# Will this change to a Trainium2 kernel pass its check?

The kernel runs 3 model parts in a row (falcon3, mt5d, qwen306) on the 8 cores of one Trainium2 chip. It is written with Tile and Bass and kept as a source tree under src/, which a build step joins into one file. The check builds it, runs it in the instruction-level simulator with the race detector on, and compares the outputs with a reference. The source before the change passes.

## The change

~~~diff
--- a/src/schedule.py
+++ b/src/schedule.py
@@ -53,18 +53,17 @@
             load.gate_up(k, group)
         load.down(k)
         ffn.finish(k)
+        down.first(k)
+        down.product(k, (4, 5))
         k.G.wait(p.down_in[7])
     memory.send(k)
-    with Section(k):
-        k.w.hold_for(k.m.ck_all, k.m.cv_all)
-        m_load.first(k)
-        down.first(k)
-        down.product(k, (4, 5))
     down.send(k, 0, 6)
 def mt5d(k):
     p = k.m
     with Section(k):
         tables(k, LN_EXP)
+        k.w.hold_for(p.ck_all, p.cv_all)
+        m_load.first(k)
         k.w.hold_for(k.f.part_in)
         m_load.second(k)
         down.product(k, range(6, 13))
~~~

## Review

The diff removes the Section that held hold_for, m_load.first, down.first and down.product, and moves those calls into neighbouring Sections of src/schedule.py. What does the schedule file look like around these Sections, and which modules supply memory, m_load, down and Section?

~~~text
$ cat -n src/schedule.py | sed -n '1,80p'
1	from src.common.consts import Consts
2	from src.common.exchange import Exchange
3	from src.common.kernel import Kernel
4	from src.common.lines import Section
5	from src.common.norms import Columns
6	from src.falcon3 import attention, down, ffn, front, load, plan, reduce, wo
7	from src.mt5d import attention as m_attention, cross, ffn as m_ffn, load as m_load, memory, out, plan as m_plan, qkv, reduce as m_reduce
8	from src.qwen306 import attention as q_attention, cache, ffn as q_ffn, load as q_load, plan as q_plan, qkv as q_qkv
9	LN_EXP, SILU, GELU = "natural_log_exp_and_others", "silu_and_others", "gelu_apprx_tanh_and_others"
10	def tables(k, name):
11	    k.act.preload_act_table_set(name)
12	def falcon3(k):
13	    p = k.f
14	    with Section(k):
15	        tables(k, LN_EXP)
16	        k.rank = k.pe.partition_id()
17	        load.x(k)
18	        load.gain(k)
19	        k.c.make(k)
20	        load.turn_rows(k)
21	        k.c.load(k)
22	        k.c.load_core(k)
23	        load.qkv(k)
24	        load.wo(k)
25	        load.gate_up(k, 0)
26	        m_load.memory(k)
27	        k.c.make_rest(k)
28	        front.run(k, attention.start)
29	        front.own_x(k)
30	        attention.first(k)
31	        k.section.uses("PVAG", *k.c.all)
32	    attention.send(k, 0)
33	    with Section(k):
34	        attention.second(k)
35	    attention.send(k, 1)
36	    with Section(k):
37	        memory.turn(k)
38	        memory.project(k)
39	    for t in range(2):
40	        with Section(k):
41	            wo.run(k, t)
42	        wo.send(k, t)
43	    with Section(k):
44	        wo.squares(k)
45	        wo.residual(k)
46	    wo.send_squares(k)
47	    wo.send_residual(k)
48	    with Section(k):
49	        k.w.hold_for(p.x1_all[1])
50	        ffn.start(k)
51	        tables(k, SILU)
52	        for group in (1, 2, 3):
53	            load.gate_up(k, group)
54	        load.down(k)
55	        ffn.finish(k)
56	        k.G.wait(p.down_in[7])
57	    memory.send(k)
58	    with Section(k):
59	        k.w.hold_for(k.m.ck_all, k.m.cv_all)
60	        m_load.first(k)
61	        down.first(k)
62	        down.product(k, (4, 5))
63	    down.send(k, 0, 6)
64	def mt5d(k):
65	    p = k.m
66	    with Section(k):
67	        tables(k, LN_EXP)
68	        k.w.hold_for(k.f.part_in)
69	        m_load.second(k)
70	        down.product(k, range(6, 13))
71	        qkv.begin(k, reduce.add_up(k, 0, 6, 4, k.V))
72	        qkv.mask(k)
73	        down.product(k, (13,))
74	        h = p.norm.end(k.bank[5], p.h[:])
75	        down.product(k, (14, 15))
76	        qkv.keys_values(k, h)
77	        k.section.uses("P", p.h)
78	    qkv.send(k)
79	    down.send(k, 6, 16)
80	    memory.tail(k)
~~~

Lines 48 to 70 show memory.send between the FFN Section and the removed one; down.first now precedes memory.send, while hold_for and m_load.first now follow down.send at line 63. What does Section do at entry and exit, and what does uses record?

~~~text
$ cat -n src/common/lines.py | sed -n '1,80p'
1	class Counter:
2	    def __init__(self, k, name):
3	        self.sem, self.n, self.base = k.tc.alloc_semaphore(name), 0, 0
4	        k.counters.append(self)
5	    def up(self, ins, by=1):
6	        ins.then_inc(self.sem, by)
7	        self.n += by
8	        return self, self.n
9	class Line(Counter):
10	    def __init__(self, k, eng, name):
11	        super().__init__(k, name)
12	        self.eng, self.seen, self.name = eng, {}, name
13	    def wait(self, *marks):
14	        for m in marks:
15	            if m is None:
16	                continue
17	            who, n = m
18	            if n > who.base and n > self.seen.get(who, 0):
19	                self.eng.wait_ge(who.sem, n - who.base)
20	                self.seen[who] = n
21	class Section:
22	    def __init__(self, k):
23	        self.k, self.done, self.rest = k, {}, {}
24	    def __enter__(self):
25	        for c in self.k.counters:
26	            c.base = c.n
27	        self.body = self.k.tc.tile_critical(done=self.done)
28	        self.body.__enter__()
29	        self.k.section = self
30	        return self
31	    def finish(self, mark, *tensors):
32	        who, n = mark
33	        self.done.setdefault((who.sem, n - who.base), []).extend(t[:] for t in tensors)
34	    def uses(self, engines, *tensors):
35	        for t in tensors:
36	            self.rest.setdefault(id(t), (t, set()))[1].update(engines)
37	    def __exit__(self, *exc):
38	        if exc[0] is None:
39	            for c in self.k.counters:
40	                if c.n > c.base:
41	                    self.finish((c, c.n))
42	            for t, engines in self.rest.values():
43	                lines = [getattr(self.k, e) for e in engines]
44	                lines = [c for c in lines if c.n > c.base]
45	                assert lines, f"no engine of {engines} has a mark here: {t.name}"
46	                for c in lines:
47	                    self.finish((c, c.n), t)
48	        self.k.section = None
49	        return self.body.__exit__(*exc)
~~~

Section opens a tile_critical, sets every counter's base to its n, and at exit records final counts in done; Line.wait drops marks not above the base, so marks from earlier Sections give no wait. What do down.first, down.product and down.send read, wait for and release?

~~~text
$ cat -n src/falcon3/down.py | sed -n '1,80p'
1	from src.common.tokens import pairs
2	def move(k, i, b, full):
3	    p = k.f
4	    line, copy = (k.V, k.dve.tensor_copy) if i % 2 else (k.A, k.act.copy)
5	    line.wait(full)
6	    for at, n in ((0, 24), (24, 8)):
7	        src = b[:, 8 * at:8 * at + 8 * n].rearrange("p (s n) -> p s n", s=8)
8	        last = copy(p.part[:, :, 32 * i + at:32 * i + at + n], src)
9	    p.bank_free[i % 4] = line.up(last)
10	def matmul(k, i, j):
11	    p = k.f
12	    k.P.wait(p.hid_in[j], p.down_in[j])
13	    return k.pe.matmul(k.bank[i % 4][:, 0:256], p.down[:, j, pairs(i)], p.hid[:, j, :], start=j == 0, stop=j == 7)
14	def first(k):
15	    p = k.f
16	    k.P.wait(*(p.bank_free[i] for i in range(4)))
17	    for j in range(8):
18	        for i in range(4):
19	            mm = matmul(k, i, j)
20	            if j == 7:
21	                move(k, i, k.bank[i], k.P.up(mm))
22	    k.section.uses("P", p.down)
23	    k.section.uses("VA", p.part)
24	def product(k, tiles):
25	    p = k.f
26	    for i in tiles:
27	        k.P.wait(p.bank_free[i % 4])
28	        for j in range(8):
29	            mm = matmul(k, i, j)
30	        move(k, i, k.bank[i % 4], k.P.up(mm))
31	    k.section.uses("P", p.down, p.hid)
32	    k.section.uses("VA", p.part)
33	    for i in tiles:
34	        k.section.uses("V" if i % 2 else "A", k.bank[i % 4])
35	def send(k, lo, hi, block=False):
36	    p = k.f
37	    k.x.scatter(p.part_in[:, :, 32 * lo:32 * hi], p.part[:, :, 32 * lo:32 * hi], "R p S f -> S p R f", block)
~~~

Line.wait gives no wait for marks from before a Section's entry. down.matmul waits on hid_in and down_in, and first waits on four bank_free marks. In the changed kernel these marks are above the base, so Line.wait no longer drops them on that ground. What sets bank_free and hid_in, on which lines, and which banks does the FFN leave in use?

~~~text
$ cat -n src/falcon3/ffn.py | sed -n '1,80p'
1	from src.common import norms
2	from src.common.kernel import ACT, ALU
3	from src.falcon3.config import DIM
4	def factor_columns(k):
5	    p = k.f
6	    b = k.bank[7]
7	    for t in range(2):
8	        mm = k.pe.matmul(b[:, 256 + t:257 + t], p.ssq_all[:, 128 * t:128 * t + 128], k.c.ones_f[0:8, 0:1], start=True, stop=True)
9	    p.factors_in = norms.rsqrt(k, p.small[:, 12:14], b[:, 256:258], DIM, k.P.up(mm))
10	def factor_rows(k):
11	    p, rows = k.f, []
12	    for t in range(2):
13	        k.P.wait(*rows)
14	        rows.append(norms.across(k, p.rbc[:, 128 * t:128 * t + 128], p.small[:, 12 + t:13 + t], p.diag2, k.bank[7], t, p.factors_in))
15	    return rows
16	def gate_up(k, m, t, group):
17	    p = k.f
18	    for i, w in enumerate((p.gate, p.up)):
19	        out = k.bank[m][:, 256 * i + 128 * t:256 * i + 128 * t + 128]
20	        for j in range(4 * group, 4 * group + 4):
21	            mm = k.pe.matmul(out, w[:, j, 128 * m:128 * m + 128], p.x1_all[t][:, j // 2, 128 * (j % 2):128 * (j % 2) + 128],
22	                             start=i == 0 and j == 0 and t == 0, stop=j == 15, skip_group_check=True)
23	    return mm
24	def unit(k, m, full):
25	    p = k.f
26	    g, act = p.glu[m % 2], p.act[m % 2]
27	    last = p.hid_in[m - 2] if m >= 2 else None
28	    k.V.wait(full, *p.rows, last)
29	    scaled = k.V.up(k.dve.tensor_tensor(g[:], k.bank[m][:].rearrange("p (i n) -> p i n", i=2),
30	                                        p.rbc[:].unsqueeze(1).to_broadcast([128, 2, 256]), ALU.mult))
31	    k.A.wait(scaled, last)
32	    p.bank_free[m] = scaled
33	    return k.A.up(k.act.activation(act[:], g[:, 0, :], ACT.Silu))
34	def close(k, m, act_in):
35	    p = k.f
36	    k.V.wait(act_in)
37	    return k.V.up(k.dve.tensor_tensor(p.hid[:, m, :], p.act[m % 2][:], p.glu[m % 2][:, 1, :], ALU.mult))
38	def start(k):
39	    p = k.f
40	    p.hid_in, p.bank_free = [], {}
41	    k.P.wait(*p.ffn_in[0])
42	    for t in range(2):
43	        for m in range(7):
44	            mm = gate_up(k, m, t, 0)
45	            if t == 1 and m == 0:
46	                p.started = k.P.up(mm)
47	    factor_columns(k)
48	def finish(k):
49	    p, acts = k.f, []
50	    for group in (1, 2, 3):
51	        k.P.wait(*p.ffn_in[group])
52	        for m in range(8):
53	            if group == 1 and m == 7:
54	                p.rows = factor_rows(k)
55	                k.P.wait(*p.rows)
56	                for t in range(2):
57	                    gate_up(k, 7, t, 0)
58	            gate_up(k, m, 0, group)
59	            mm = gate_up(k, m, 1, group)
60	            if group == 3:
61	                acts.append(unit(k, m, k.P.up(mm)))
62	                if m:
63	                    p.hid_in.append(close(k, m - 1, acts[m - 1]))
64	    p.hid_in.append(close(k, 7, acts[7]))
65	    k.section.uses("P", p.gate, p.up, *p.x1_all, p.ssq_all, p.diag2, p.hid, k.c.ones_f)
66	    k.section.uses("VA", p.small, p.rbc, *p.glu, *p.act, *k.bank, k.c.ident_f, k.c.eps)
~~~

The matmuls in down take their weights from p.down, loaded by load.down in the same Section. What do load.gate_up and load.down issue, and on which queues?

~~~text
$ cat -n src/falcon3/load.py | sed -n '1,80p'
1	def x(k):
2	    p = k.f
3	    src = k.ins["falcon3_x"].rearrange("(t p) d -> p t d", p=128)
4	    p.x_in = [k.w.load(p.x_rows, p.x_rows[:, t, :], src[:, t, :]) for t in range(2)]
5	def paired(k, tensor, name, lo, hi):
6	    src = k.ins[name].rearrange("(c p m) n -> p c (m n)", p=128, m=2)
7	    dst = tensor[:].rearrange("p (c m) n -> p c (m n)", m=2)
8	    return k.w.load(tensor, dst[:, lo:hi], src[:, lo:hi])
9	def qkv(k):
10	    p = k.f
11	    p.w_in = {"q": [], "k": [], "v": []}
12	    for names in ("qk", "v"):
13	        for h in range(2):
14	            for n in names:
15	                w = getattr(p, "w" + n)
16	                src = k.ins["falcon3_w_" + n].rearrange("(p kt) n -> p kt n", kt=16)
17	                p.w_in[n].append(k.w.load(w, w[:, 8 * h:8 * h + 8, :], src[:, 8 * h:8 * h + 8, :]))
18	def gain(k):
19	    p, b = k.f, k.batch[0]
20	    b.load(p.gain_raw, p.gain_raw[:], k.ins["falcon3_g_a"].rearrange("(p kt) -> p kt", p=128))
21	    k.V.wait(b.close())
22	    p.gain_in = k.V.up(k.dve.tensor_copy(p.gain[:], p.gain_raw[:]))
23	    k.section.uses("VA", p.gain, p.gain_raw)
24	def turn_rows(k):
25	    p, b = k.f, k.batch[1]
26	    for dst, name in ((p.cos_rows, "falcon3_cos"), (p.sin_rows, "falcon3_sin")):
27	        b.load(dst, dst[:], k.ins[name].rearrange("(p t) d -> p t d", t=2))
28	def wo(k):
29	    for h in range(2):
30	        paired(k, k.f.wo, "falcon3_w_o", 4 * h, 4 * h + 4)
31	def gate_up(k, group, which="gate up"):
32	    p = k.f
33	    for n in which.split():
34	        p.ffn_in.setdefault(group, []).append(paired(k, getattr(p, n), "falcon3_w_" + n, 2 * group, 2 * group + 2))
35	def down(k):
36	    src = k.ins["falcon3_w_down"].rearrange("(k p) n -> p k n", p=128)
37	    k.f.down_in = [k.w.load(k.f.down, k.f.down[:, j, :], src[:, j, :]) for j in range(8)]
~~~

The hold_for call moves past down.send and names ck_all and cv_all before part_in is named. Where in src is hold_for defined and called, and which objects have it?

~~~text
$ grep -rnE 'hold_for|part_in|ck_all|cv_all' src
src/schedule.py:49:        k.w.hold_for(p.x1_all[1])
src/schedule.py:59:        k.w.hold_for(k.m.ck_all, k.m.cv_all)
src/schedule.py:68:        k.w.hold_for(k.f.part_in)
src/schedule.py:82:        k.w.hold_for(*p.v_all)
src/schedule.py:102:        k.w.hold_for(p.h_all)
src/schedule.py:115:        k.w.hold_for(k.m.next_in)
src/schedule.py:155:    into = (*f.mix_all, *f.x1_all, f.ssq_all, f.x1_own, f.part_in, m.k_all, *m.v_all, m.ck_all, m.cv_all, m.h_all, m.part_in, m.next_in, q.sum1, q.sum2)
src/common/stream.py:17:    def hold_for(self, *tensors):
src/mt5d/reduce.py:7:    k.V.wait(added(k, b, lambda s: p.part_in[:, s, :], 144))
src/mt5d/reduce.py:16:    k.section.uses("P", p.part_in, p.y1T, c.ident)
src/mt5d/cross.py:53:    k.section.uses("P", p.q, p.ck_all, p.cv_all, p.cv_tail, *p.cp, *p.cpT, p.mix, k.c.ident)
src/mt5d/plan.py:16:        self.ck_all = D.take("m_ck_all", [128, 8, 480], BF16, (F_FFN, M_CROSS))
src/mt5d/plan.py:17:        self.cv_all = D.take("m_cv_all", [128, 8, 384], BF16, (F_FFN, M_CROSS))
src/mt5d/plan.py:30:        self.part_in = B.take("m_part_in", [128, 8, 144], BF16, (M_FFN, Q_ATT))
src/mt5d/memory.py:35:    k.x.gather(p.ck_all[:], p.ck[:].rearrange("p m n -> p (m n)"), "R p f -> S p R f")
src/mt5d/memory.py:36:    k.x.gather(p.cv_all[:], p.cv[:], "R p f -> S p R f")
src/mt5d/memory.py:44:    return k.m.ck_all[64 * i:64 * i + 64, 4 * a:4 * a + 4, 160 * j + lo:160 * j + hi]
src/mt5d/memory.py:48:    return k.m.cv_all[:, 4 * (h // 6) + tile, 64 * (h % 6):64 * (h % 6) + 64]
src/mt5d/ffn.py:43:    k.x.scatter(p.part_in[:], p.part[:].rearrange("p s i n -> p s (i n)"), "R p S f -> S p R f")
src/falcon3/down.py:37:    k.x.scatter(p.part_in[:, :, 32 * lo:32 * hi], p.part[:, :, 32 * lo:32 * hi], "R p S f -> S p R f", block)
src/falcon3/reduce.py:7:        k.pe.matmul(b[:, 0:n], c.ident[:], p.part_in[:, s, 32 * lo:32 * hi], start=s == 0, stop=False)
src/falcon3/reduce.py:12:    k.section.uses("P", p.part_in, p.x1_own, c.ident)
src/falcon3/plan.py:19:        self.part_in = a.region("E", 0).take("f_part_in", [128, 8, 512], BF16, (F_DOWN, M_SELF))
~~~

unit sets bank_free to the VectorE mark after scaling bank m and finish appends the mark that close returns to hid_in, so down.first waits on real marks in the merged Section. hold_for is at src/common/stream.py:17. What do hold_for and load do: do they block a queue until named tensors are written, and does load use rotating semaphores?

~~~text
$ cat -n src/common/stream.py | sed -n '1,80p'
1	from src.common.lines import Counter
2	DEPTH = 4
3	class Stream:
4	    def __init__(self, k):
5	        self.k, self.line = k, k.S
6	        self.slots = [Counter(k, f"w{i}") for i in range(DEPTH)]
7	        self.i = 0
8	    def load(self, tensor, dst, src):
9	        slot = self.slots[self.i % DEPTH]
10	        self.i += 1
11	        self.line.wait((slot, slot.n))
12	        mark = slot.up(self.line.eng.dma_start(out=dst, in_=src), 16)
13	        self.k.section.finish(mark, tensor)
14	        return mark
15	    def hold(self, *marks):
16	        self.line.wait(*marks)
17	    def hold_for(self, *tensors):
18	        sp = self.line.eng
19	        sp.keepalive_nop([sp.lower_ap(t[:]) for t in tensors])
20	        self.k.section.uses("P", *tensors)
21	class Batch:
22	    def __init__(self, k, name):
23	        self.k, self.count, self.tensors = k, Counter(k, name), {}
24	    def load(self, tensor, dst, src):
25	        self.count.up(self.k.act.dma_start(out=dst, in_=src), 16)
26	        self.tensors[id(tensor)] = tensor
27	    def close(self):
28	        mark = (self.count, self.count.n)
29	        self.k.section.finish(mark, *self.tensors.values())
30	        return mark
~~~

src/falcon3/plan.py:19 places part_in in region E over F_DOWN to M_SELF. The change moves down.first into the Section with the FFN. Where and for which stages are part, down, hid, act, glu, small and rbc placed?

~~~text
$ cat -n src/falcon3/plan.py | sed -n '1,70p'
1	from src.common.arena import BF16, F32
2	from src.common.stages import F_ATT, F_DOWN, F_DOWN2, F_FFN, F_FFN2, F_FRONT, F_WO, F_WO2, M_QKV, M_SELF
3	EARLY = (F_FRONT, F_FRONT)
4	class Plan:
5	    def __init__(self, a):
6	        self.ffn_in = {}
7	        A = a.region("A")
8	        self.x_rows = A.take("f_x_rows", [128, 2, 2048], BF16, EARLY)
9	        self.xT = A.take("f_xT", [128, 16, 256], BF16, EARLY)
10	        self.wq, self.wk, self.wv = (A.take(f"f_w{n}", [128, 16, 256], BF16, EARLY) for n in "qkv")
11	        self.wo = A.take("f_wo", [128, 16, 256], BF16, (F_FRONT, F_WO2))
12	        self.gate, self.up = (a.region(f"B{i}").take(f"f_{n}", [128, 16, 1024], BF16, (F_FRONT, F_FFN)) for i, n in enumerate(("gate", "up")))
13	        self.down = a.region("C").take("f_down", [128, 8, 2048], BF16, (F_FRONT, M_QKV))
14	        E = a.region("E")
15	        self.mix_all = [E.take(f"f_mix_all{t}", [128, 8, 256], BF16, (F_ATT, F_WO2)) for t in range(2)]
16	        self.x1_all = [E.take(f"f_x1_all{t}", [128, 8, 256], BF16, (F_WO, F_FFN2)) for t in range(2)]
17	        self.x1_own = E.take("f_x1_own", [128, 8, 64], BF16, (F_WO2, M_SELF))
18	        self.ssq_all = E.take("f_ssq_all", [8, 256], F32, (F_WO, F_FFN))
19	        self.part_in = a.region("E", 0).take("f_part_in", [128, 8, 512], BF16, (F_DOWN, M_SELF))
20	        self.part = a.region("E", 8).take("f_part", [128, 8, 512], BF16, (F_DOWN, M_QKV))
21	        self.junk = a.region("E", 8).take("f_junk", [128, 2048], BF16, EARLY)
22	        S = a.region("S", 0, 8)
23	        self.q, self.k, self.v = (S.take(f"f_{n}", [128, 2, 256], BF16, (F_FRONT, F_ATT)) for n in "qkv")
24	        self.mix = [S.take(f"f_mix{t}", [128, 256], BF16, (F_ATT, F_WO2)) for t in range(2)]
25	        self.x_ownT = S.take("f_x_ownT", [128, 2, 256], BF16, (F_FRONT, F_WO2))
26	        self.rbc = S.take("f_rbc", [128, 256], F32, (F_FRONT, F_FFN2))
27	        self.small = S.take("f_small", [128, 16], F32, (F_FRONT, F_FFN))
28	        F = a.region("S", 8, 9)
29	        self.t1, self.t2 = (F.take(f"f_t{i}", [128, 2, 256], F32, EARLY) for i in (1, 2))
30	        self.cos, self.sin = (F.take(f"f_{n}", [128, 256], F32, EARLY) for n in ("cos", "sin"))
31	        self.cos_rows, self.sin_rows = (F.take(f"f_{n}_rows", [128, 2, 128], BF16, EARLY) for n in ("cos", "sin"))
32	        self.diag = F.take("f_diag", [128, 2, 128], F32, EARLY)
33	        self.gain, self.gain_raw = F.take("f_gain", [128, 16], F32, EARLY), F.take("f_gain_raw", [128, 16], BF16, EARLY)
34	        W = a.region("S", 8, 8)
35	        self.x1f = [W.take(f"f_x1f{t}", [128, 2, 128], F32, (F_WO, F_FFN)) for t in range(2)]
36	        self.x1g = [W.take(f"f_x1g{t}", [128, 256], BF16, (F_WO, F_FFN)) for t in range(2)]
37	        self.sq = [W.take(f"f_sq{t}", [128, 256], BF16, (F_WO, F_WO2)) for t in range(2)]
38	        self.x1b = W.take("f_x1b", [128, 8, 64], BF16, (F_WO, F_FFN))
39	        self.ssq = W.take("f_ssq", [1, 256], F32, (F_WO, F_FFN))
40	        self.diag2 = W.take("f_diag2", [128, 2, 128], F32, (F_WO, F_FFN))
41	        T = a.region("S", 17, 4)
42	        self.s = [T.take(f"f_s{t}", [128, 256], F32, (F_ATT, F_ATT)) for t in range(2)]
43	        self.p = [T.take(f"f_p{t}", [128, 256], BF16, (F_ATT, F_ATT)) for t in range(2)]
44	        self.pT = [T.take(f"f_pT{t}", [128, 2, 128], BF16, (F_ATT, F_ATT)) for t in range(2)]
45	        self.hid = a.region("S", 0).take("f_hid", [128, 8, 256], BF16, (F_FFN, M_QKV))
46	        self.act = [a.region("S", 4 + 3 * t).take(f"f_act{t}", [128, 256], F32, (F_FFN, F_FFN2)) for t in range(2)]
47	        self.glu = [a.region("S", 16 + 2 * t).take(f"f_glu{t}", [128, 2, 256], F32, (F_FFN, F_FFN2)) for t in range(2)]
48	        Y = a.region("S", 8, 5)
49	        self.y0T = Y.take("f_y0T", [128, 16, 32], BF16, (F_DOWN, M_SELF))
50	        self.y0r = Y.take("f_y0r", [32, 2048], BF16, (F_DOWN, M_SELF))
~~~

f_part is placed in region E at 8 from F_DOWN, while x1_all in E lives to F_FFN2. Likely overlap: the merged Section writes part and reads x1_all. hold_for is a keepalive nop on S without a mark. How does Arena turn offsets and lives into memory?

~~~text
$ cat -n src/common/arena.py | sed -n '1,60p'
1	from concourse import mybir
2	KIB = 1024
3	REGIONS = {"K": 7, "A": 48, "B0": 32, "B1": 32, "C": 32, "D": 15, "E": 18, "S": 21, "X": 2.5}
4	F32, BF16 = mybir.dt.float32, mybir.dt.bfloat16
5	SIZE = {F32: 4, BF16: 2}
6	def row_bytes(shape, dtype):
7	    size = SIZE[dtype]
8	    for n in shape[1:]:
9	        size *= n
10	    return size
11	class Arena:
12	    def __init__(self, nc):
13	        self.nc, self.total = nc, int(sum(REGIONS.values()) * KIB)
14	        self.base = -(-nc._sbuf_addr_for_side(None) // 32) * 32
15	        self.slab = nc.alloc_sbuf_tensor("slab", [128, self.total], mybir.dt.uint8)
16	        self.taken = []
17	        self.bank = [nc.alloc_psum_tensor(f"bank{i}", [128, 512], F32) for i in range(8)]
18	    def place(self, name, shape, dtype, at, live):
19	        end = at + row_bytes(shape, dtype)
20	        assert at % 32 == 0 and end <= self.total, (name, at, end)
21	        for other, lo, hi, span in self.taken:
22	            apart = at >= hi or end <= lo or live[0] > span[1] or span[0] > live[1]
23	            assert apart, f"{name} {at}..{end} {live} meets {other} {lo}..{hi} {span}"
24	        self.taken.append((name, at, end, live))
25	        return self.nc.alloc_sbuf_tensor_at(name, list(shape), dtype, offset=self.base + at)
26	    def region(self, name, at=0.0, size=None):
27	        names = list(REGIONS)
28	        start = int(sum(REGIONS[n] for n in names[:names.index(name)]) * KIB)
29	        end = start + int(REGIONS[name] * KIB)
30	        at = start + int(at * KIB)
31	        return Region(self, at, end if size is None else at + int(size * KIB))
32	class Region:
33	    def __init__(self, arena, at, end):
34	        self.arena, self.at, self.end = arena, at, end
35	    def take(self, name, shape, dtype, live):
36	        t = self.arena.place(name, shape, dtype, self.at, live)
37	        self.at += -(-row_bytes(shape, dtype) // 32) * 32
38	        assert self.at <= self.end, f"{name}: region over by {self.at - self.end}"
39	        return t
~~~

Arena places by fixed offsets, checks alignment and ends, and lets placements share bytes if their stage lives are apart; E gives x1_all offsets 8192 to 16384, exactly those of f_part at 8 KiB. Section enters k.tc.tile_critical with a done map. Which pages in docs describe done and criticals?

~~~text
$ grep -rnE 'tile_critical|done=|wait_inc|acquire|tc\.collective' docs
(library or docs, not printed)
~~~

The grep pointed to docs/trainium-docs/programming-models/02-tile.md lines 118 to 160 for criticals. In a Section with done, what does each engine wait for and on which instruction?

~~~text
$ cat -n docs/trainium-docs/programming-models/02-tile.md | sed -n '116,166p'
(library or docs, not printed)
~~~

With done, Tile has a body instruction wait for earlier work on its own tensors and leaves order inside the body to the kernel; Section lists the counters that rose in it. Which src lines touch x1_all, bank_free, hid_in or down_in besides those printed?

~~~text
$ grep -rnE 'x1_all|bank_free|hid_in|down_in|p\.part\b|f\.part\b|\.started|w_in\["w[kvq]"\]' src
src/schedule.py:49:        k.w.hold_for(p.x1_all[1])
src/schedule.py:56:        k.G.wait(p.down_in[7])
src/schedule.py:127:        q_ffn.parts(k, p.wo, p.mix, 2, 2, p.part[0], p.mix_in, p.w_in["wo"])
src/schedule.py:128:    q_ffn.send(k, p.sum1, p.part[0])
src/schedule.py:139:        q_ffn.parts(k, p.down, p.hid, 3, 2, p.part[1], hid, p.w_in["down"])
src/schedule.py:141:    q_ffn.send(k, p.sum2, p.part[1])
src/schedule.py:155:    into = (*f.mix_all, *f.x1_all, f.ssq_all, f.x1_own, f.part_in, m.k_all, *m.v_all, m.ck_all, m.cv_all, m.h_all, m.part_in, m.next_in, q.sum1, q.sum2)
src/qwen306/plan.py:40:        self.part = [E.take(f"q_part{i}", [128, 128], BF16, live) for i in range(2)]
src/qwen306/qkv.py:21:    k.P.wait(h, *p.w_in["wq"], *p.w_in["wk"], *p.w_in["wv"])
src/mt5d/plan.py:56:        self.part = E.take("m_part", [128, 8, 6, 24], BF16, (M_FFN, Q_ATT))
src/mt5d/ffn.py:34:            part = k.act.copy(p.part[:, :, 2 * u + i, :], both[:, i])
src/mt5d/ffn.py:37:    k.section.finish(part, p.part)
src/mt5d/ffn.py:43:    k.x.scatter(p.part_in[:], p.part[:].rearrange("p s i n -> p s (i n)"), "R p S f -> S p R f")
src/mt5d/qkv.py:16:    k.P.wait(h, *p.w_in["wk"])
src/mt5d/qkv.py:22:        k.P.wait(*p.w_in["wv"])
src/falcon3/down.py:8:        last = copy(p.part[:, :, 32 * i + at:32 * i + at + n], src)
src/falcon3/down.py:9:    p.bank_free[i % 4] = line.up(last)
src/falcon3/down.py:12:    k.P.wait(p.hid_in[j], p.down_in[j])
src/falcon3/down.py:16:    k.P.wait(*(p.bank_free[i] for i in range(4)))
src/falcon3/down.py:23:    k.section.uses("VA", p.part)
src/falcon3/down.py:27:        k.P.wait(p.bank_free[i % 4])
src/falcon3/down.py:32:    k.section.uses("VA", p.part)
src/falcon3/down.py:37:    k.x.scatter(p.part_in[:, :, 32 * lo:32 * hi], p.part[:, :, 32 * lo:32 * hi], "R p S f -> S p R f", block)
src/falcon3/plan.py:16:        self.x1_all = [E.take(f"f_x1_all{t}", [128, 8, 256], BF16, (F_WO, F_FFN2)) for t in range(2)]
src/falcon3/plan.py:20:        self.part = a.region("E", 8).take("f_part", [128, 8, 512], BF16, (F_DOWN, M_QKV))
src/falcon3/ffn.py:21:            mm = k.pe.matmul(out, w[:, j, 128 * m:128 * m + 128], p.x1_all[t][:, j // 2, 128 * (j % 2):128 * (j % 2) + 128],
src/falcon3/ffn.py:27:    last = p.hid_in[m - 2] if m >= 2 else None
src/falcon3/ffn.py:32:    p.bank_free[m] = scaled
src/falcon3/ffn.py:40:    p.hid_in, p.bank_free = [], {}
src/falcon3/ffn.py:46:                p.started = k.P.up(mm)
src/falcon3/ffn.py:63:                    p.hid_in.append(close(k, m - 1, acts[m - 1]))
src/falcon3/ffn.py:64:    p.hid_in.append(close(k, 7, acts[7]))
src/falcon3/ffn.py:65:    k.section.uses("P", p.gate, p.up, *p.x1_all, p.ssq_all, p.diag2, p.hid, k.c.ones_f)
src/falcon3/load.py:37:    k.f.down_in = [k.w.load(k.f.down, k.f.down[:, j, :], src[:, j, :]) for j in range(8)]
src/falcon3/wo.py:46:    k.x.gather(k.f.x1_all[t][:], k.f.x1g[t][:], "R p f -> S p R f")
~~~

The grep over src shows x1_all read at ffn.py:21 and named by schedule.py:49. Does the changed kernel pass?

## Verdict

1. The change runs down.first and product (4, 5) in the FFN Section; hold_for(ck_all, cv_all) and m_load.first go to the next Section. The old Section edge made Tile order these accesses; inside a body marks must (lines.py:18).
2. Heaviest risk: f_part shares E bytes 8192 to 16384 with x1_all (plan.py:15-20; 8*256*2 = 4096 each) and Tile orders no aliases inside a body. move waits for P's mark of a later matmul (down.py:5, 21), and P issues it behind the gate_up reads (ffn.py:21). The S nop precedes the group loads that P awaits (ffn.py:51). Closed.
3. hid, down and banks 0 to 3: down.py:12 and 16 wait on hid_in, down_in and bank_free, now marks above the base (ffn.py:32, 63-64). Closed.
4. Blocking: S waits for ck_all, then part_in. memory.send and down.send precede that Section.
5. Next Section: ffn.py:65-66 lists all banks, hid and act; down.py lists part and down. Open: whether the old Section drained; likely harmless.

Forecast: passes.

## The check

~~~text
tile_stack_falcon3_mt5d_qwen306.py: 40 modules, 1625 lines
Relative error of output 0 in the simulator: 4.502e-03
Relative error of output 1 in the simulator: 7.182e-03
Relative error of output 2 in the simulator: 7.093e-03
1 passed
~~~

## What the pass rests on

The check passed with relative errors of 4.502e-03, 7.182e-03 and 7.093e-03, so the forecast holds, and whether the old Section drained was not shown. The hid_in wait at down.py:12 was dropped by Line.wait before the change and is real now for blocks 2 to 7. Does the kernel fail once that wait alone is gone?

down.first reads f_hid in the body that writes it, and Tile puts no waits between the instructions of one body. The wait on hid_in[j] at down.py:12 makes P follow V's close of column block j. The bank_free waits at line 16 reach only unit(3), which itself waited for hid_in[1] (ffn.py:27-28), so blocks 2 to 7 lose their order against V's writes. down_in is a load on S and orders nothing on V. The race detector should report f_hid between V's write and P's read, likely even if the timing leaves the bytes right.

~~~diff
--- a/src/falcon3/down.py
+++ b/src/falcon3/down.py
@@ -9,7 +9,7 @@
     p.bank_free[i % 4] = line.up(last)
 def matmul(k, i, j):
     p = k.f
-    k.P.wait(p.hid_in[j], p.down_in[j])
+    k.P.wait(p.down_in[j])
     return k.pe.matmul(k.bank[i % 4][:, 0:256], p.down[:, j, pairs(i)], p.hid[:, j, :], start=j == 0, stop=j == 7)
 def first(k):
     p = k.f
~~~

Data race: the build should succeed and the simulator should stop with RaceCondition on f_hid, between a vector write from ffn.py line 37 and a matmul read from down.py line 13.

~~~text
tile_stack_falcon3_mt5d_qwen306.py: 40 modules, 1625 lines
E   concourse.bass_interp.WorkerRaceCondition: Worker process crashed during simulation: 1 (exit code 1), 2 (exit code 1), 3 (exit code 1), 4 (exit code 1), 5 (exit code 1), 6 (exit code 1), 7 (exit code 1), 8 (exit code 1)
E   Worker 1 raised bass_rust.RaceCondition: Single-core race (core 0)
E   READ(timed_kernel/f_hid_157) without proper synchronization with prior op WRITE(timed_kernel/f_hid_157) which is DVE instruction #55, but this READ is only synchronized with DVE instructions through #54.
E   Prior Instruction I-1402 : DVE TensorTensor wait:S[act]>=29 out=[dt.bfloat16@timed_kernel/f_hid_157_set+512:[[2048, 128], [1, 256]]] in=[dt.float32@timed_kernel/f_act0_158_set:[[256, 128], [1, 256]], dt.float32@timed_kernel/f_glu0_160_set+256:[[512, 128], [1, 256]]] op=AluOpType.mult  update:S[dve]++1 layer=timed_kernel
E   Current Instruction I-1512 :  PE Matmult wait:S[w0]>=112 out=[dt.float32@bank0_set:[[512, 128], [1, 256]]] in=[dt.bfloat16@timed_kernel/f_hid_157_set+512:[[2048, 128], [1, 256]], dt.bfloat16@timed_kernel/f_down_115_set+4096:[[16384, 128], [2, 128]]] start_tensor_calc=False stop_tensor_calc=False tile_size=(128, 128) tile_position=(0, 0)  layer=timed_kernel
E   Prior WRITE AP: PhysicalAccessPattern(ap=[[2048, 128], [1, 256]], offset=512, dtype=dt.bfloat16, dynamic_ap_info=None, memref='timed_kernel/f_hid_157', memsetref='timed_kernel/f_hid_157_set', shape_register=None, bass_ap=None)
E   Current READ AP: PhysicalAccessPattern(ap=[[2048, 128], [1, 256]], offset=512, dtype=dt.bfloat16, dynamic_ap_info=None, memref='timed_kernel/f_hid_157', memsetref='timed_kernel/f_hid_157_set', shape_register=None, bass_ap=None)
E   Shadow view of prior WRITE:274
E   Shadow view of current READ:274
E   Prior Instruction Traceback:
E     File "test_sim_stack_falcon3_mt5d_qwen306.py", line 1161, in test_tile_stack_falcon3_mt5d_qwen306
E       _rtest()
E     File "test_sim_stack_falcon3_mt5d_qwen306.py", line 867, in test_tile_stack_falcon3_mt5d_qwen306
E       _ret = tile_stack_falcon3_mt5d_qwen306_kernel(tc, ins, outs)
E     File "src/main.py:6, in tile_stack_falcon3_mt5d_qwen306_kernel
E       schedule__run(tc, ins, outs)
E     File "src/schedule.py:157, in schedule__run
E       schedule__falcon3(k)
E     File "src/schedule.py:55, in schedule__falcon3
E       falcon3_ffn__finish(k)
E     File "src/falcon3/ffn.py:63, in falcon3_ffn__finish
E       p.hid_in.append(falcon3_ffn__close(k, m - 1, acts[m - 1]))
E     File "src/falcon3/ffn.py:37, in falcon3_ffn__close
E       return k.V.up(k.dve.tensor_tensor(p.hid[:, m, :], p.act[m % 2][:], p.glu[m % 2][:, 1, :], common_kernel__ALU.mult))
E   Current Instruction Traceback:
E     File "test_sim_stack_falcon3_mt5d_qwen306.py", line 1161, in test_tile_stack_falcon3_mt5d_qwen306
E       _rtest()
E     File "test_sim_stack_falcon3_mt5d_qwen306.py", line 867, in test_tile_stack_falcon3_mt5d_qwen306
E       _ret = tile_stack_falcon3_mt5d_qwen306_kernel(tc, ins, outs)
E     File "src/main.py:6, in tile_stack_falcon3_mt5d_qwen306_kernel
E       schedule__run(tc, ins, outs)
E     File "src/schedule.py:157, in schedule__run
E       schedule__falcon3(k)
E     File "src/schedule.py:56, in schedule__falcon3
E       falcon3_down__first(k)
E     File "src/falcon3/down.py:19, in falcon3_down__first
E       mm = falcon3_down__matmul(k, i, j)
E     File "src/falcon3/down.py:13, in falcon3_down__matmul
E       return k.pe.matmul(k.bank[i % 4][:, 0:256], p.down[:, j, common_tokens__pairs(i)], p.hid[:, j, :], start=j == 0, stop=j == 7)
E   caused by RuntimeError: in instruction I-1512: OpDebugInfo(OpDebugInfoData { op_name: None, tensorizer_id: None, filename: Some("tile_stack_falcon3_mt5d_qwen306.py"), lineno: Some(393), bass_funcname: Some("falcon3_down__matmul"), kernel_name: Some("test_tile_stack_falcon3_mt5d_qwen306:timed_kernel"), 
E   (The other workers' errors are in this exception's `raised`, and on stderr.)
1 failed
~~~

## Why

In the changed kernel, down.first reads f_hid in the same Section in which ffn.py:37 writes it. Per 02-tile.md, Tile puts no waits between instructions of one tile_critical body. The hid_in marks now exceed the counter's base, so for blocks 2 to 7 Line.wait turns the call at down.py:12 into a wait of P on the dve semaphore. The changed kernel passed; with hid_in alone removed, RaceCondition named f_hid at offset 512, block 2: the matmul was synchronized with DVE through #54, while the write was #55. The runs do not isolate the order between f_part and x1_all, which share bytes, or the moved loads.

To carry away: f_hid's write and down.first's read passed in separate Sections, where Line.wait skips the hid_in marks, and in one Section with the hid_in wait, while one Section without it raced.

Read before the verdict: src/schedule.py:1-80, src/common/lines.py:1-80, src/falcon3/down.py:1-80, src/falcon3/ffn.py:1-80, src/falcon3/load.py:1-80, src/common/stream.py:1-80, src/falcon3/plan.py:1-70, src/common/arena.py:1-60, docs/trainium-docs/programming-models/02-tile.md:116-166.
